# Will this change to a Trainium2 kernel pass its check?

The kernel runs 3 model parts in a row (retnet, hunyuan, clip) on the 8 cores of one Trainium2 chip. It is written with Tile and Bass and kept as a source tree under src/, which a build step joins into one file. The check builds it, runs it in the instruction-level simulator with the race detector on, and compares the outputs with a reference. The source before the change passes.

## The change

~~~diff
--- a/src/hunyuan/config.py
+++ b/src/hunyuan/config.py
@@ -20,16 +20,17 @@
     }
 ORDER_QKV = """
 qk0 apply2 apply3 norm1 turn2 mo4 rs4 qkv2 apply4 qk1 mo5 rs5 norm2 qkv3 apply5 turn4 qk2 norm3
-qkv4 norm4 own qkv5 qk3 norm5 max1 qk4 qk5 modo
+qkv4 norm4 own qkv50 qk3 qkv51 norm5 max1 qk4 qk5 modo
 """
+QKV_CUT = 6
 ORDER_HEADS = """
 S00 S01 S02 warm3 R0 S10 S11 S12 E00 R1 M200 E01 M210 M201 E02 M211 M202 E10 M212 E11 V00 R2 M300 E12 V01 M310 M301
 E20 M311 V02 M302 E21 M312 V10 V11 R3 E22 V12 X0 E30 V20 E31 V21 E32 V22 V30 V31 V32 X1
 """
-ORDER_OUTPUT = "text kv0 kn0 kv1 kn1 vecs gateo base warm2 mix0 warm5 mix1 gain share open o0 o4 o8"
+ORDER_OUTPUT = "text kv0 kn0 kv1 kn1 vecs gain share gateo base warm4 mix0 warm2 mix1 open o0 o4 o8"
 ORDER_CROSS = """
-cq0 bco cq1 cn0 cs0 cq2 cn1 cs1 cq3 cn2 ct0 late cs2 cv0 cn3 ct1 cs3 cv1 ct2 modx land warm2 tx0 cv2 ct3
-co0 cv3 tx5 co5 tx8 warm1 co8
+cq0 bco cq1 cn0 cs0 cq2 cn1 cs1 cq3 cn2 ct0 late cs2 cv0 cn3 ct1 cs3 modx cv1 ct2 land warm2 tx0 cv2 ct3
+co0 cv3 tx5 co5 tx8 warm1 modf co8
 """
 PARTS = {0: 5, 5: 8, 8: KT}
 
--- a/src/hunyuan/ffn.py
+++ b/src/hunyuan/ffn.py
@@ -9,15 +9,17 @@
     L.s3 = L.keep("s3", [P, KT, 2], BF)
     two_parts(L, L.s3, L.modT[:, KT:2 * KT])
 @scoped
-def prepare_up(L):
-    nc, s3 = L.nc, L.s3
-    bps, L.bup = L.bank("bup", [P, HT, 2]), L.keep("bup", [P, HT])
+def shift_up(L):
+    L.bup_ps = L.bank("bup", [P, HT, 2])
     for kt in range(KT):
-        w = L.wup.row(kt)
-        products(L, [(bps[:, ht, :], w[:, 128 * ht:128 * ht + 128], s3[:, kt, :], ht == 0 and kt == 0, kt == KT - 1)
+        products(L, [(L.bup_ps[:, ht, :], L.wup.row(kt)[:, 128 * ht:128 * ht + 128], L.s3[:, kt, :], ht == 0 and kt == 0, kt == KT - 1)
                      for ht in range(HT)])
+@scoped
+def scale_up(L):
+    nc, L.bup = L.nc, L.keep("bup", [P, HT])
+    for kt in range(KT):
         nc.vector.tensor_scalar(L.wup.row(kt), L.wup.row(kt), L.modT[:, 2 * KT + kt:2 * KT + kt + 1], None, ALU.mult)
-    nc.vector.tensor_reduce(L.bup[:], bps[:], AXX, ALU.add)
+    nc.vector.tensor_reduce(L.bup[:], L.bup_ps[:], AXX, ALU.add)
     nc.vector.tensor_tensor(L.bup[:], L.bup[:], L.vec["b_up"], ALU.add)
 GATE_TILES = 3
 def own_features(L, engine):
--- a/src/hunyuan/layer.py
+++ b/src/hunyuan/layer.py
@@ -11,8 +11,8 @@
     centre, co_part, cq_group, cq_norm, cross_scores, cross_turn, cross_values, deviation, squares, turn_mix2,
 )
 from src.hunyuan.ffn import (
-    DOWN_COLS, down_empty, down_finish, down_matmul, down_sum, own_gate, prepare_up, residual_rows, split_gate, split_shift,
-    up_first, up_second,
+    DOWN_COLS, down_empty, down_finish, down_matmul, down_sum, own_gate, residual_rows, scale_up, shift_up, split_gate,
+    split_shift, up_first, up_second,
 )
 from src.hunyuan.loads import (
     EARLY, bias_rows, head_rows, plan_cond, plan_down, plan_late_vectors, plan_o, plan_square, plan_text, plan_up, plan_wmod,
@@ -98,7 +98,7 @@
     "open": loads_go_on, "o": o_group,
     "cq": cq_group, "bco": output_bias, "cn": cq_norm, "cs": cross_scores, "ct": cross_turn, "late": lambda L: L.stream.later("w_up", plan_up(L), L.Vall),
     "cv": cross_values, "tx": turn_mix2, "co": co_part,
-    "modx": lambda L: modulate(L, L.wm345, COLS[0:KT], L.heads_block, L.m345, "mod345"), "land": land,
+    "modx": lambda L: modulate(L, L.wm345, COLS[0:KT], L.heads_block, L.m345, "mod345"), "land": land, "modf": ffn_modulation,
 }
 def take_rows(L, handover, y):
     L.y, L.before = y, handover
@@ -119,7 +119,7 @@
     L.wcq, L.wco = square(L, {"w_cq": 4, "w_cq_late": 2}), square(L, {"w_co": 6})
     plan_cq, plan_co = plan_square(L, L.wcq, "w_cq", cut=2), plan_square(L, L.wco, "w_co")
     L.wm345, plan_m345 = plan_wmod(L, "w_mod345", 33 * 128, 33 * 128, pieces=3)
-    L.stream.prefetch("cross", [plan_o(L, slice(EARLY, None)), plan_cq, plan_co[:3], L.gate, plan_m345, plan_co[3:]])
+    L.stream.prefetch("cross", [plan_o(L, slice(EARLY, None)), plan_cq, L.gate, plan_co[:3], plan_m345, plan_co[3:]])
 def output(L):
     residual_tiles(L)
     run(L, ORDER_OUTPUT, STEPS)
@@ -133,17 +133,16 @@
     for i, (k0, k1) in enumerate(((0, 3), (3, KT))):
         block.share(L.cAll[0][:, :, k0:k1, :], L.cT[:, 0, k0:k1, :], f"first{i}")
     squares(L)
+    shift_up(L)
     deviation(L)
     block.share(L.rall[:], L.rstd[:], "rstd")
     block.share(L.cAll[1][:], L.cT[:, 1, :, :], "second")
     L.stream.later("w_down", plan_down(L), L.rall)
     L.nc.scalar.preload_act_table(ACTF.Gelu_apprx_tanh)
     ffn_tiles(L)
-    ffn_modulation(L)
-    prepare_up(L)
-    own_gate(L)
+    scale_up(L)
 def up(L):
-    up_first(L, lambda: residual_rows(L))
+    up_first(L, lambda: (own_gate(L), residual_rows(L)))
     L.recv = [L.take("recv", "recv", [P, 8, SL], BF) for _ in range(NT)]
     for ht in range(HT):
         up_second(L, ht)
--- a/src/hunyuan/qkv.py
+++ b/src/hunyuan/qkv.py
@@ -4,7 +4,7 @@
 from src.common.products import product, turn
 from src.common.tiles import spread
 from src.hunyuan.attention import early_max
-from src.hunyuan.config import D, E, KT, NT, SL
+from src.hunyuan.config import D, E, KT, NT, QKV_CUT, SL
 @scoped
 def ln_moments(L, tt):
     st = L.st[tt] = L.lnst.next()
@@ -32,14 +32,15 @@
             scale, shift = L.mod01[:, KT + kt:KT + kt + 1], L.mod01[:, kt:kt + 1]
             affine(L, act, L.hT[:, kt, 128 * tt:128 * (tt + 2)], tpv[:, kk, :], scale, shift)
 @scoped
-def qkv_matmul(L, tt):
-    qk, vv = L.bank("qk", [P, 2, SL]), L.bank("v", [P, SL])
-    for kt in range(KT):
+def qkv_matmul(L, tt, half=None):
+    if not half:
+        L.acc[tt] = L.bank("qk", [P, 2, SL]), L.bank("v", [P, SL])
+    qk, vv = L.acc[tt]
+    for kt in {None: range(KT), 0: range(0, QKV_CUT), 1: range(QKV_CUT, KT)}[half]:
         lhs, ends = L.hT[:, kt, 128 * tt:128 * tt + 128], kt == KT - 1
         for i in range(2):
             product(L, qk[:, i, :], [(lhs, L.wqkv[i][:, kt, :])], opens=i == 0 and kt == 0, closes=ends, shared=True)
-        product(L, vv[:], [(lhs, L.wqkv[2][:, kt, :])], opens=kt == 0, closes=ends)
-    L.acc[tt] = qk, vv
+        product(L, vv[:], [(lhs, L.wqkv[2][:, kt, :])], opens=kt == 0, closes=ends, shared=half is not None)
 @scoped
 def qkv_norm(L, tt):
     add = L.nc.vector.tensor_tensor
--- a/src/hunyuan/text.py
+++ b/src/hunyuan/text.py
@@ -21,11 +21,11 @@
     z = L.ztext.next()
     bias = L.bckv[:].rearrange("p (a e) -> p a e", e=E)
     L.nc.vector.tensor_tensor(z[:], kv[:].rearrange("p a (h e) -> p (a h) e", e=E), bias, ALU.add)
-    L.nc.gpsimd.tensor_copy(L.vc[:, i, :, 0:E], z[:, 2:4, :])
+    L.nc.vector.tensor_copy(L.vc[:, i, :, 0:E], z[:, 2:4, :])
     L.kz[i] = z
 @scoped
 def text_norm(L, i):
-    L.kn[i] = rms_heads(L, L.kz[i][:, 0:2, :], L.zntext.next()[:, 0:2, :])
+    L.kn[i] = rms_heads(L, L.kz[i][:, 0:2, :], L.zntext.next()[:, 0:2, :], L.nc.vector)
 @scoped
 def text_gain(L):
     tq = L.bank("textk", [P, 2, 2, 128], BF)
--- a/src/schedule.py
+++ b/src/schedule.py
@@ -6,7 +6,7 @@
 from src.retnet import layer as retnet
 BETWEEN = """
 r:x3 h:w0 h:begin0 h:small0 h:sq0 r:D0 r:X5 r:x2 r:x4 r:x5 r:n2 r:U2 h:index h:cond0 r:D1 h:mod0 r:F0 r:t2 r:n3 r:U3
-h:mod1 h:wo0 r:D2 h:mod2 r:F1 r:t3 r:n4 h:mod3 h:mo0 r:U4 h:store0 h:heads0 h:early0 h:bias0 r:D3 h:gains0 r:F2 r:t4 r:n5 h:mo1 r:U5
+h:mod1 h:wo0 r:D2 h:mod2 r:F1 r:t3 r:n4 h:mod3 h:mo0 r:U4 h:store0 h:heads0 h:early0 h:bias0 r:D3 h:gains0 r:t4 r:F2 r:n5 h:mo1 r:U5
 """
 LAST = """
 h:store1 h:tables0 h:rs0 h:rs1 r:D4 h:apply0 h:apply1 r:t5 h:finish0 r:D5 r:F3 h:turn0 r:F4 h:mo2 h:rs2
~~~

## Review

The diff splits qkv5, reorders output and cross steps, and splits prepare_up into shift_up and scale_up. Which files does src/ hold?

~~~text
$ wc -l src/*
     1 src/NAME
   206 src/build.py
   122 src/clip/attention.py
    78 src/clip/config.py
    40 src/clip/exchanges.py
    58 src/clip/ffn.py
    88 src/clip/layer.py
    76 src/clip/loads.py
    57 src/clip/norm.py
    34 src/clip/output.py
    84 src/clip/plan.py
    87 src/clip/project.py
    98 src/clip/start.py
    61 src/common/arena.py
    66 src/common/arms.py
    25 src/common/dry.py
    32 src/common/exchange.py
    47 src/common/handover.py
    21 src/common/machine.py
   158 src/common/memory.py
    14 src/common/names.py
    46 src/common/norms.py
    27 src/common/order.py
   208 src/common/planner.py
    27 src/common/products.py
    29 src/common/relay.py
     9 src/common/softmax.py
    80 src/common/stream.py
    21 src/common/tiles.py
    29 src/common/vectors.py
    47 src/hunyuan/attention.py
    34 src/hunyuan/config.py
    88 src/hunyuan/cross.py
    86 src/hunyuan/ffn.py
   178 src/hunyuan/layer.py
    63 src/hunyuan/loads.py
    70 src/hunyuan/mod.py
    33 src/hunyuan/output.py
    78 src/hunyuan/plan.py
    69 src/hunyuan/qkv.py
    37 src/hunyuan/text.py
    24 src/main.py
    44 src/retnet/config.py
    59 src/retnet/ffn.py
    62 src/retnet/layer.py
    42 src/retnet/loads.py
    78 src/retnet/plan.py
    35 src/retnet/project.py
    42 src/retnet/retention.py
   145 src/retnet/start.py
    44 src/retnet/stats.py
    38 src/schedule.py
  3325 total
~~~

The listing shows src/ has 3325 lines, with hunyuan/layer.py at 178 lines as the body of the changed layer. What do the steps and stream orders in lines 81 to 160 do, from the step table to the feed-forward start?

~~~text
$ cat -n src/hunyuan/layer.py | sed -n '81,160p'
81	    split_gate(L)
82	    split_shift(L)
83	def land(L):
84	    own_tiles(L)
85	    L.cross_block = open_block(L, [*L.cAll, L.rall, L.x2tok], "first0 first1 second rstd x2tok")
86	STEPS = {
87	    "w": first_weights, "small": small_loads, "wo": second_weights, "sq": first_square, "store": store_early, "begin": begin, "heads": lambda L, _: head_tiles(L), "tables": begin_norm, "cond": lambda L, _: silu_cond(L),
88	    "early": lambda L, _: turn_early_vectors(L), "bias": lambda L, _: spread_qkv_bias(L),
89	    "gains": lambda L, _: turn_head_vectors(L),
90	    "mod": modulate_first,
91	    "finish": finish_first, "mo": ln_moments, "rs": ln_rstd, "apply": ln_apply,
92	    "turn": turn_tiles, "qkv": qkv_matmul, "norm": qkv_norm, "own": share_own_rows, "index": read_index,
93	    "modo": lambda L: modulate(L, L.wm2, COLS[0:KT], L.heads_block, L.m2, "mod2"), "qk": qk_turn, "max": early_max,
94	    "E": exp_scores, "V": weigh_values, "M": maxima, "S": last_max, "R": max_row, "X": send_mix,
95	    "warm": lambda L, n: L.warm(n), "text": text_turn,
96	    "kv": text_kv, "kn": text_norm, "vecs": turn_vectors, "gateo": lambda L: finish_mod(L, L.m2[:], 0, 1),
97	    "base": residual_base, "mix": turn_mix, "gain": text_gain, "share": text_share,
98	    "open": loads_go_on, "o": o_group,
99	    "cq": cq_group, "bco": output_bias, "cn": cq_norm, "cs": cross_scores, "ct": cross_turn, "late": lambda L: L.stream.later("w_up", plan_up(L), L.Vall),
100	    "cv": cross_values, "tx": turn_mix2, "co": co_part,
101	    "modx": lambda L: modulate(L, L.wm345, COLS[0:KT], L.heads_block, L.m345, "mod345"), "land": land,
102	}
103	def take_rows(L, handover, y):
104	    L.y, L.before = y, handover
105	def project(L):
106	    attention_tiles(L)
107	    exchanged_tiles(L)
108	    L.heads_block = open_block(
109	        L, [L.m2, L.m345, L.xown, L.Kall, L.Vall, *L.mixg], "mod2 mod345 xown keys values mix0 mix1 sent_keys sent_values")
110	    L.stream.hold([L.before.landed[NT - 1]])
111	    for tt in range(2, NT):
112	        L.before.store(tt)
113	    L.stream.prefetch("text", [plan_text(L), plan_late_vectors(L)])
114	    text_tiles(L)
115	    run(L, ORDER_QKV, STEPS)
116	def attention(L):
117	    run(L, ORDER_HEADS, STEPS)
118	    L.gate = L.stream.gate("keys_sent")
119	    L.wcq, L.wco = square(L, {"w_cq": 4, "w_cq_late": 2}), square(L, {"w_co": 6})
120	    plan_cq, plan_co = plan_square(L, L.wcq, "w_cq", cut=2), plan_square(L, L.wco, "w_co")
121	    L.wm345, plan_m345 = plan_wmod(L, "w_mod345", 33 * 128, 33 * 128, pieces=3)
122	    L.stream.prefetch("cross", [plan_o(L, slice(EARLY, None)), plan_cq, plan_co[:3], L.gate, plan_m345, plan_co[3:]])
123	def output(L):
124	    residual_tiles(L)
125	    run(L, ORDER_OUTPUT, STEPS)
126	def cross(L):
127	    L.x2T = L.xpT
128	    cross_tiles(L)
129	    run(L, ORDER_CROSS, STEPS)
130	def second_norm(L):
131	    block = L.cross_block
132	    centre(L)
133	    for i, (k0, k1) in enumerate(((0, 3), (3, KT))):
134	        block.share(L.cAll[0][:, :, k0:k1, :], L.cT[:, 0, k0:k1, :], f"first{i}")
135	    squares(L)
136	    deviation(L)
137	    block.share(L.rall[:], L.rstd[:], "rstd")
138	    block.share(L.cAll[1][:], L.cT[:, 1, :, :], "second")
139	    L.stream.later("w_down", plan_down(L), L.rall)
140	    L.nc.scalar.preload_act_table(ACTF.Gelu_apprx_tanh)
141	    ffn_tiles(L)
142	    ffn_modulation(L)
143	    prepare_up(L)
144	    own_gate(L)
145	def up(L):
146	    up_first(L, lambda: residual_rows(L))
147	    L.recv = [L.take("recv", "recv", [P, 8, SL], BF) for _ in range(NT)]
148	    for ht in range(HT):
149	        up_second(L, ht)
150	    L.handover = Handover(L, "handover.second", NT, SL)
151	    L.down_block = L.handover.open([f"{n}{tt}" for n in ("recv", "rows") for tt in range(NT)], also=L.recv)
152	SPARE = NT - 1
153	def down(L, host):
154	    for tt in range(NT):
155	        if tt == SPARE:
156	            yield Cost(("pe", 0.0))
157	            host.plan.phase(0)
158	        part = L.part.next()
159	        for i, cols in enumerate(DOWN_COLS):
160	            ends = i == len(DOWN_COLS) - 1
~~~

Lines 81 to 160 of src/hunyuan/layer.py showed the step table and second_norm calling ffn_tiles, ffn_modulation, prepare_up and own_gate in that order. Which tiles do own_gate, split_shift, up_first and up_second in src/hunyuan/ffn.py take and read?

~~~text
$ cat -n src/hunyuan/ffn.py | sed -n '1,80p'
1	import concourse.bass as bass
2	from src.common.names import ACTF, ALU, AXX, BF, P
3	from src.common.order import scoped
4	from src.common.products import product, products, summed, turn
5	from src.common.tiles import rows, spread
6	from src.hunyuan.config import D, HALF, HT, KT, OWN, SL
7	from src.hunyuan.mod import two_parts
8	def split_shift(L):
9	    L.s3 = L.keep("s3", [P, KT, 2], BF)
10	    two_parts(L, L.s3, L.modT[:, KT:2 * KT])
11	@scoped
12	def prepare_up(L):
13	    nc, s3 = L.nc, L.s3
14	    bps, L.bup = L.bank("bup", [P, HT, 2]), L.keep("bup", [P, HT])
15	    for kt in range(KT):
16	        w = L.wup.row(kt)
17	        products(L, [(bps[:, ht, :], w[:, 128 * ht:128 * ht + 128], s3[:, kt, :], ht == 0 and kt == 0, kt == KT - 1)
18	                     for ht in range(HT)])
19	        nc.vector.tensor_scalar(L.wup.row(kt), L.wup.row(kt), L.modT[:, 2 * KT + kt:2 * KT + kt + 1], None, ALU.mult)
20	    nc.vector.tensor_reduce(L.bup[:], bps[:], AXX, ALU.add)
21	    nc.vector.tensor_tensor(L.bup[:], L.bup[:], L.vec["b_up"], ALU.add)
22	GATE_TILES = 3
23	def own_features(L, engine):
24	    core = L.m.index(engine)
25	    return core * KT // 8 - core // 7, (core * KT % 8) * (SL // KT) + core // 7 * 128
26	def split_gate(L):
27	    L.m5 = L.keep("m5", [P, GATE_TILES, 2], BF)
28	    first, _ = own_features(L, L.nc.vector)
29	    two_parts(L, L.m5, L.modT[:, bass.ds(first + 3 * KT, GATE_TILES)])
30	@scoped
31	def own_gate(L):
32	    ps = L.bank("gate", [P, 4, 128])
33	    for i in range(GATE_TILES):
34	        product(L, ps[:, i, :], [(L.m5[:, i, j:j + 1].to_broadcast([P, 128]), L.ident[:]) for j in range(2)])
35	    _, at = own_features(L, L.nc.scalar)
36	    L.nc.scalar.copy(L.gsl[:], rows(ps[:])[:, bass.ds(at, SL)])
37	@scoped
38	def residual_rows(L):
39	    gb = L.keep("gb5", [P, KT])
40	    L.nc.vector.tensor_tensor(gb[:], L.modT[:, 3 * KT:4 * KT], L.vec["b_down"], ALU.mult)
41	    xb = L.take("xb", "xb", [P, KT, OWN], BF)
42	    L.nc.vector.tensor_tensor(xb[:], L.x2T[:], spread(gb[:], OWN), ALU.add)
43	    for m0, m1 in ((0, 6), (6, KT)):
44	        tp = L.bank("x2", [P, 8, 128], BF)
45	        turn(L, [(tp[0:OWN, m - m0, :], xb[:, m, :]) for m in range(m0, m1)])
46	        L.nc.scalar.copy(L.x2rows[:, 128 * m0:128 * m1], rows(tp[0:OWN, 0:m1 - m0, :]))
47	    L.cross_block.send(L.x2tok[:], L.x2rows[:], "x2tok", rearrange="R (t j) (S n) -> S (R j) t n", sizes={"j": 16, "n": SL})
48	def _up_term(L, hf, ht, kt):
49	    return L.wup.row(kt)[:, 128 * ht:128 * ht + 128], L.cAll[hf][:, :, kt, :]
50	def _up_finish(L, up, hf, ht):
51	    u = L.u3.next()
52	    L.nc.vector.tensor_tensor(u[:], up[:], L.rall[:, :, HALF * hf:HALF * hf + HALF], ALU.mult)
53	    dst = L.hid[:, ht, 3 * hf:3 * hf + 3, :].rearrange("p i (r j) -> p r i j", r=8)
54	    L.nc.scalar.activation(dst, u[:].rearrange("p r (i j) -> p r i j", j=16), ACTF.Gelu_apprx_tanh, bias=L.bup[:, ht:ht + 1])
55	@scoped
56	def up_first(L, meanwhile):
57	    ups = [L.bank("up", [P, 8, HALF]) for _ in range(HT)]
58	    for kt in range(KT):
59	        for ht in range(HT):
60	            product(L, ups[ht][:], [_up_term(L, 0, ht, kt)], opens=kt == 0, closes=kt == KT - 1)
61	    meanwhile()
62	    for ht in range(HT):
63	        _up_finish(L, ups[ht], 0, ht)
64	@scoped
65	def up_second(L, ht):
66	    _up_finish(L, summed(L, "up", [P, 8, HALF], [_up_term(L, 1, ht, kt) for kt in range(KT)]), 1, ht)
67	DOWN_COLS = slice(0, 512), slice(512, 1024), slice(1024, D)
68	@scoped
69	def down_matmul(L, host, tt, cols):
70	    n, d = cols.stop - cols.start, host.bank("mm", [P, 512])
71	    product(L, d[:, 0:n], [(L.hid[:, ht, tt, :], L.wdn.row(ht)[:, cols]) for ht in range(HT)])
72	    return d
73	@scoped
74	def down_empty(L, tt, d, part, cols):
75	    L.nc.scalar.copy(part[:, cols], d[:, 0:cols.stop - cols.start])
76	    if cols is DOWN_COLS[-1]:
77	        L.down_block.send(L.recv[tt][:], part[:], f"recv{tt}", rearrange="R p (S n) -> S p R n", sizes={"n": SL})
78	@scoped
79	def down_sum(L, host, tt):
80	    return summed(host, "t", [P, SL], [(L.ident[:], L.recv[tt][:, c, :]) for c in range(8)])
~~~

The step table ties names to functions, and the placement of tiles was not shown there. Where in src/hunyuan/plan.py are the residual, cross, own and feed-forward tiles created, and in which memory areas?

~~~text
$ cat -n src/hunyuan/plan.py | sed -n '1,78p'
1	from src.common.arena import Tenant
2	from src.common.machine import Layer
3	from src.common.names import BF, F32, P
4	from src.common.products import keep_warm
5	from src.common.tiles import filled
6	from src.hunyuan.config import D, E, EPS, H, HALF, HT, KT, M_TXT, NT, OWN, SL, T
7	PER_TILE = "st xn acc qn kn kz wqkv squared weights turned"
8	class Hunyuan(Layer):
9	    def __init__(self, m, ins, out):
10	        super().__init__(m, Tenant(m.arena, "hunyuan"), ins, out)
11	        for name in PER_TILE.split():
12	            setattr(self, name, {})
13	    def keep(self, name, shape, dtype=F32):
14	        return self.take("keep", name, shape, dtype)
15	    def warm(self, n):
16	        keep_warm(self, self.bank("warm", [P, 512]), self.ones, n)
17	def modulation_tiles(L):
18	    L.m01, L.m2, L.m345 = (L.keep(f"mall{n}", [P, 8, n]) for n in (22, 11, 33))
19	def constants(L):
20	    L.ones = filled(L.nc.vector, L.keep("ones", [P, 512], BF), 1.0)
21	    L.eps = filled(L.nc.vector, L.keep("eps", [P, 1]), EPS)
22	    L.modT, L.gsl = L.keep("modT", [P, 66]), L.keep("gsl", [P, SL])
23	def head_tiles(L):
24	    nc = L.nc
25	    L.qT, L.kT = (L.take("qkv", n, [P, 2, T], BF) for n in ("qT", "kT"))
26	    L.V = L.take("qkv", "V", [P, NT, 2, E + 1], BF)
27	    nc.gpsimd.memset(L.qT[64:128, :, :], 0.0)
28	    nc.gpsimd.memset(L.kT[64:128, :, :], 0.0)
29	    nc.gpsimd.memset(L.kT[96:97, :, :], 1.0)
30	    nc.gpsimd.memset(L.V[:, :, :, E:E + 1], 1.0)
31	def exchanged_tiles(L):
32	    take, ring = (lambda *how: L.take("heads", *how)), (lambda *how: L.mem.ring("heads", *how))
33	    L.Kall = take("Kall", [P, 8, 2, M_TXT], BF)
34	    L.Vall = take("Vall", [P, 8, 2, 2, E + 1], BF)
35	    L.mixg = [take(f"mixg{hf}", [HALF, 8, SL], BF) for hf in range(2)]
36	    L.ztext, L.zntext = ring("ztext", [P, 4, E], F32, 2), ring("zntext", [P, 4, E], BF, 2)
37	    L.xown = take("xown", [OWN, 8, *L.before.slot], L.before.dtype)
38	    L.u = ring("u", [P, 4, OWN], F32, 2)
39	def norm_tiles(L):
40	    L.xh = L.mem.ring("norm", "xh", [P, D], BF, 4)
41	    L.lnst = L.mem.ring("keep", "lnst", [P, 3], F32, 4)
42	    L.triples = filled(L.nc.vector, L.keep("triples", [P, 6 * -(-KT // 2) * 2]), P // 2)
43	def qkv_tiles(L):
44	    L.hT = L.take("hT", "hT", [P, KT, T], BF)
45	    L.z, L.zn = L.mem.ring("z", "z", [P, 4, E], F32, 3), L.mem.ring("z", "zn", [P, 4, E], BF, 4)
46	    L.sq, L.ss = L.mem.ring("keep", "sq", [P, E], BF, 2), L.mem.ring("keep", "ss", [P, 4], F32, 4)
47	def attention_tiles(L):
48	    ring = L.mem.ring
49	    L.pt, L.mix = ring("scores", "pt", [P, NT, 384], BF, 3), ring("scores", "mix", [P, 3, SL], BF, 2)
50	    L.neg, L.negb = ring("keep", "neg", [P, 3, 2], F32, 4), ring("keep", "negb", [P, 3], BF, 4)
51	    L.rec = ring("keep", "rec", [P, 3], F32, 2)
52	    L.units = [{"id": (hf, h), "neg": L.neg.next()} for hf in range(2) for h in range(2)]
53	    for hf in range(2):
54	        L.units[2 * hf]["mix"] = L.units[2 * hf + 1]["mix"] = L.mix.next()
55	def residual_tiles(L):
56	    L.xpT, L.x1T = (L.take("residual", n, [P, KT, OWN]) for n in ("xpT", "x1T"))
57	    L.x1b, L.mixT = (L.take(n, n, [P, KT, OWN], BF) for n in ("x1b", "mixT"))
58	def cross_tiles(L):
59	    L.qc = L.take("own", "qc", [E, H, OWN], BF)
60	    take, ring = (lambda *how: L.take("cross", *how)), (lambda *how: L.mem.ring("cross", *how))
61	    L.p, L.cpt = ring("p", [OWN, 4, M_TXT], BF, 2), ring("cpt", [P, 8, OWN], BF, 2)
62	    L.mix2, L.mix2T = take("mix2", [OWN, H, E], BF), take("mix2T", [P, KT, OWN], BF)
63	    L.q2 = ring("q2", [E, 4, OWN], BF, 2)
64	    L.x2b, L.csq = take("x2b", [P, KT, OWN], BF), take("csq", [P, 2, KT, HALF], BF)
65	    L.cneg, L.crec = (L.mem.ring("keep", n, [OWN, 4], F32, 2) for n in ("cneg", "crec"))
66	    L.rq = L.keep("rq", [OWN, H])
67	def own_tiles(L):
68	    L.rstd = L.take("rstd", "rstd", [P, OWN])
69	    L.cT = L.take("own", "cT", [P, 2, KT, HALF], BF)
70	    L.x2rows = L.take("own", "x2rows", [OWN, D], BF)
71	    L.rall = L.take("own", "rall", [P, 8, OWN])
72	    L.x2tok = L.take("x2tok", "x2tok", [P, NT, SL], BF)
73	    L.cAll = [L.take("gathered", "cAll", [P, 8, KT, HALF], BF) for _ in range(2)]
74	def ffn_tiles(L):
75	    ring = L.mem.ring
76	    L.hid = L.take("hid", "hid", [P, HT, NT, P], BF)
77	    L.part, L.u3 = ring("part", "part", [P, D], BF, 3), ring("up", "u3", [P, 8, HALF], F32, 3)
78	    L.gated, L.o = ring("down", "gated", [P, SL], F32, 2), ring("o", "o", [P, SL], BF, NT)
~~~

keep, bank and take were used, and where they place a tile was not shown. What do lines 81 to 158 of src/common/memory.py do about banks, lifetimes and warm?

~~~text
$ cat -n src/common/memory.py | sed -n '81,158p'
81	98272   7680   clip.w_o              hunyuan.up        clip.layers
82	105952  7680   clip.recv             hunyuan.down      clip.layers
83	113632  25600  clip.w_down           clip.layers       clip.layers
84	139232  19456  clip.softmax          clip.start        clip.layers
85	160096  15360  clip.yall             hunyuan.up        clip.layers
86	175456 1536   clip.heads_a          hunyuan.down      clip.layers
87	211680 1152   clip.vown_a           hunyuan.down      clip.layers
88	176992 7040   clip.heads            clip.start        clip.layers
89	184032  3200   clip.x                clip.start        clip.layers
90	187232  6400   clip.hid              clip.start        clip.layers
91	193888  5120   clip.koth             hunyuan.down      clip.layers
92	199520  7680   clip.y                clip.start        clip.layers
93	207200  4480   clip.norm2            clip.start        clip.layers
94	"""
95	BANKS = """
96	retnet.v       0 7 6 0 0 0
97	retnet.g       5 4 3 2 2 6
98	retnet.qk      2 1 2 6 1 3
99	retnet.pre     0 5
100	retnet.st      2 7 1 7 5 7 2 4
101	retnet.mix     0 4 5 3 4 1
102	retnet.mixT    5 3 4 6 6 0
103	retnet.o       1 7 5 7 6 7
104	retnet.x1      5 3 2 3 2 7
105	retnet.u       4 5
106	retnet.hidT    1 6 6 6 6 6
107	retnet.d       0 1 2 3
108	retnet.sum     7
109	
110	hunyuan.cond   7
111	hunyuan.mod    7 7 3
112	hunyuan.bqkv   6
113	hunyuan.heads  7
114	hunyuan.vec    6
115	hunyuan.turn   0 1 2
116	hunyuan.qk     3 4
117	hunyuan.v      5 6
118	hunyuan.turnqk 7
119	hunyuan.max    0 1 2 3 4 5 0 1 2 0 1 5
120	hunyuan.half   0 1
121	hunyuan.exp    2 4
122	hunyuan.row    7
123	hunyuan.pv     6
124	hunyuan.text   0 1
125	hunyuan.kv     4 5
126	hunyuan.textk  6
127	hunyuan.xown   1 2
128	hunyuan.mix    3
129	hunyuan.o      0 1 2
130	hunyuan.cq     0 1
131	hunyuan.cqn    2
132	hunyuan.cs     3 4 7 3 0 1 4 7
133	hunyuan.cturn  5
134	hunyuan.cpv    6
135	hunyuan.mix2   2
136	hunyuan.co     0 1 7
137	hunyuan.mean   3
138	hunyuan.var    4
139	hunyuan.gate   5
140	hunyuan.bup    7
141	hunyuan.up     0 1 2 3 4 5
142	hunyuan.x2     6 7
143	hunyuan.warm   6 7 6 6 6 6
144	
145	clip.mm        0 1 2
146	clip.s         3 4
147	clip.t         6 7 5
148	"""
149	AREAS = {name: (int(lo), int(size), STAGES.index(a), STAGES.index(b))
150	         for lo, size, name, a, b in (line.split() for line in PLAN.splitlines() if line)}
151	TURNS = {kind: [int(b) for b in banks] for kind, *banks in (line.split() for line in BANKS.splitlines() if line)}
152	def check():
153	    for name, (lo, size, a, b) in AREAS.items():
154	        assert 0 <= lo and lo + size <= END and lo % 32 == 0 and a <= b, name
155	        for other, (lo2, size2, a2, b2) in AREAS.items():
156	            apart = lo + size <= lo2 or lo2 + size2 <= lo or b < a2 or b2 < a
157	            assert other == name or apart, (name, other)
158	    assert all(0 <= b < 8 for banks in TURNS.values() for b in banks)
~~~

Line 141 gives kind up the banks 0 to 5 and line 139 gives gate bank 5, while the change moves own_gate inside up_first; bup and the second x2 share bank 7 (lines 140, 142). How does src/common/arena.py hand out and release memory?

~~~text
$ cat -n src/common/arena.py | sed -n '1,61p'
1	from src.common.memory import AREAS, END, TURNS, check
2	from src.common.names import BF, F32, U16
3	BANK = 2048
4	def width(shape, dtype):
5	    size = 2 if dtype in (BF, U16) else 4
6	    for n in shape[1:]:
7	        size *= n
8	    return -(-size // 32) * 32
9	class Arena:
10	    def __init__(self, tc, stack):
11	        check()
12	        self.sbuf = stack.enter_context(tc.sbuf_pool(name="arena", bufs=1))
13	        self.psum = stack.enter_context(tc.psum_pool(name="banks", bufs=1))
14	        self.serial, self.turns = 0, dict.fromkeys(TURNS, 0)
15	    def area(self, name):
16	        return Area(self, name, *AREAS[name][:2])
17	    def place(self, name, shape, dtype, offset):
18	        self.serial += 1
19	        assert offset + width(shape, dtype) <= END, name
20	        return self.sbuf.tile(shape, dtype, name=f"{name}_{self.serial}", offset=offset)
21	    def bank(self, kind, shape, dtype):
22	        self.serial += 1
23	        turn, self.turns[kind] = self.turns[kind], self.turns[kind] + 1
24	        bank, name = TURNS[kind][turn % len(TURNS[kind])], kind.replace(".", "_")
25	        return self.psum.tile(shape, dtype, name=f"{name}_{self.serial}", offset=BANK * bank)
26	class Area:
27	    def __init__(self, arena, name, start, size):
28	        self.arena, self.name, self.start, self.size = arena, name, start, size
29	        self.taken = 0
30	    def at(self, name, shape, dtype, offset=0):
31	        assert offset + width(shape, dtype) <= self.size, (self.name, name, offset, self.size)
32	        return self.arena.place(name, shape, dtype, self.start + offset)
33	    def take(self, name, shape, dtype):
34	        offset, self.taken = self.taken, self.taken + width(shape, dtype)
35	        return self.at(name, shape, dtype, offset)
36	    def ring(self, name, shape, dtype, n):
37	        offset, size = self.taken, width(shape, dtype)
38	        self.taken += n * size
39	        return Ring(self, name, [offset + k * size for k in range(n)], shape, dtype)
40	class Ring:
41	    def __init__(self, area, name, places, shape, dtype):
42	        self.area, self.name, self.places, self.shape, self.dtype, self.turn = area, name, places, shape, dtype, 0
43	    def next(self, shape=None):
44	        place, self.turn = self.places[self.turn % len(self.places)], self.turn + 1
45	        return self.area.at(self.name, shape or self.shape, self.dtype, place)
46	class Tenant:
47	    def __init__(self, arena, layer):
48	        self.arena, self.layer, self.areas = arena, layer, {}
49	    def area(self, name):
50	        full = name if name in AREAS else f"{self.layer}.{name}"
51	        if full not in self.areas:
52	            self.areas[full] = self.arena.area(full)
53	        return self.areas[full]
54	    def take(self, area, name, shape, dtype=F32):
55	        return self.area(area).take(name, shape, dtype)
56	    def at(self, area, name, shape, dtype=F32, offset=0):
57	        return self.area(area).at(name, shape, dtype, offset)
58	    def ring(self, area, name, shape, dtype, n):
59	        return self.area(area).ring(name, shape, dtype, n)
60	    def bank(self, kind, shape, dtype=F32):
61	        return self.arena.bank(f"{self.layer}.{kind}", shape, dtype)
~~~

src/common/arena.py line 25 places each bank tile at an explicit offset of a PSUM pool. What do the pages in docs say about tiles with explicit offsets, overlapping tiles and releases?

~~~text
$ grep -rnE 'offset=|overlap|release|evict' docs
(library or docs, not printed)
~~~

Line 57 of src/hunyuan/ffn.py allocates HT up tiles, so HT decides whether bank 5 is taken while own_gate runs. What are HT, KT and the constants in src/hunyuan/config.py?

~~~text
$ cat -n src/hunyuan/config.py | sed -n '1,34p'
1	from src.common.names import ALL_AXES, P
2	T, D, H, E = 768, 1408, 16, 88
3	KT = D // P
4	NT = T // P
5	M_TXT, D_TXT = 256, 1024
6	HID = 6144 // 8
7	HT = HID // P
8	SL = D // 8
9	OWN = T // 8
10	HALF = OWN // 2
11	SCALE = 0.106600358
12	EPS = 1e-6
13	def input_shard_spec():
14	    cols, rows, vec = (None, ALL_AXES), (ALL_AXES, None), (ALL_AXES,)
15	    return {
16	        "cond": cols, "w_mod": rows,
17	        "w_q": cols, "w_k": cols, "w_v": cols, "b_q": vec, "b_k": vec, "b_v": vec,
18	        "w_ck": cols, "w_cv": cols, "b_ck": vec, "b_cv": vec,
19	        "w_up": cols, "b_up": vec, "w_down": rows,
20	    }
21	ORDER_QKV = """
22	qk0 apply2 apply3 norm1 turn2 mo4 rs4 qkv2 apply4 qk1 mo5 rs5 norm2 qkv3 apply5 turn4 qk2 norm3
23	qkv4 norm4 own qkv5 qk3 norm5 max1 qk4 qk5 modo
24	"""
25	ORDER_HEADS = """
26	S00 S01 S02 warm3 R0 S10 S11 S12 E00 R1 M200 E01 M210 M201 E02 M211 M202 E10 M212 E11 V00 R2 M300 E12 V01 M310 M301
27	E20 M311 V02 M302 E21 M312 V10 V11 R3 E22 V12 X0 E30 V20 E31 V21 E32 V22 V30 V31 V32 X1
28	"""
29	ORDER_OUTPUT = "text kv0 kn0 kv1 kn1 vecs gateo base warm2 mix0 warm5 mix1 gain share open o0 o4 o8"
30	ORDER_CROSS = """
31	cq0 bco cq1 cn0 cs0 cq2 cn1 cs1 cq3 cn2 ct0 late cs2 cv0 cn3 ct1 cs3 cv1 ct2 modx land warm2 tx0 cv2 ct3
32	co0 cv3 tx5 co5 tx8 warm1 co8
33	"""
34	PARTS = {0: 5, 5: 8, 8: KT}
~~~

The configuration gives HID 768 and P divides it into HT = 6, so six up tiles fill banks 0 to 5. The docs hits pointed to docs/trainium-docs/programming-models/02-tile.md lines 48 to 61 on tile offsets, where overlapping tiles get waits. Which waits does a later tile get, and what happens to a read of the earlier tile that follows it in program order?

~~~text
$ cat -n docs/trainium-docs/programming-models/02-tile.md | sed -n '44,68p'
(library or docs, not printed)
~~~

Line 48 of 02-tile.md says a placed tile's first write waits for the last use of the tiles written before it on its bytes; line 62 names a deadlock of the compile for a single instruction whose input tile and output tile share bytes. Does src/main.py fix the instruction order, or may Tile's scheduler reorder engines?

~~~text
$ cat -n src/main.py | sed -n '1,24p'
1	from contextlib import ExitStack
2	from src import schedule
3	from src.clip.config import input_shard_spec as spec_clip
4	from src.clip.plan import Clip
5	from src.common.machine import Machine
6	from src.hunyuan.config import input_shard_spec as spec_hunyuan
7	from src.hunyuan.plan import Hunyuan
8	from src.retnet.config import input_shard_spec as spec_retnet
9	from src.retnet.plan import RetNet
10	LAYERS = (("retnet", RetNet, spec_retnet), ("hunyuan", Hunyuan, spec_hunyuan), ("clip", Clip, spec_clip))
11	def input_shard_spec():
12	    return {f"{name}_{k}": v for name, _, spec in LAYERS for k, v in spec().items()}
13	def tile_stack_retnet_hunyuan_clip_b_kernel(tc, ins, outs):
14	    with ExitStack() as stack:
15	        m = Machine(tc, stack)
16	        stack.enter_context(tc.manual_schedule())
17	        layers = []
18	        for (name, layer, _), out in zip(LAYERS, outs):
19	            mine = {k[len(name) + 1:]: v for k, v in ins.items() if k.startswith(name + "_")}
20	            layers.append(layer(m, mine, out))
21	        R, H, C = layers
22	        schedule.first_layer(R, H)
23	        schedule.second_layer(R, H, C)
24	        schedule.third_layer(H, C)
~~~

src/main.py line 16 opens manual_schedule with no engine list. What do the docs pages say about the order in which Tile's scheduler issues instructions, priorities and manual_schedule?

~~~text
$ grep -rnE 'manual_schedule|program order|priority|reorder' docs/trainium-docs/programming-models
(library or docs, not printed)
~~~

The docs hits pointed to 02-tile.md line 184 onwards, which says each engine then issues in written order, so the wait of gate for the sixth up tile decides. The gate hazard in bank 5 rests on lines read so far, and the reordered cross and second_norm steps are a further place for hazards. Which banks, engines and tiles do cs, cv, co, squares and deviation in src/hunyuan/cross.py use around modx, modf and bup?

~~~text
$ cat -n src/hunyuan/cross.py | sed -n '18,88p'
18	                sums.append((acc[0:m, i, :], L.wcq.row(kt)[:, c0:c0 + m], L.x1b[:, kt, :], i == 0 and kt == 0, kt == KT - 1))
19	    products(L, sums)
20	    hs = slice(4 * g, 4 * g + 4)
21	    L.nc.vector.tensor_tensor(L.qc[0:E, hs, :], acc[0:E, :, :], spread(L.heads["b_cq"][:, hs], OWN), ALU.add)
22	    L.squared[g] = L.q2.next()
23	    L.nc.scalar.activation(L.squared[g][:], L.qc[0:E, hs, :], ACTF.Square)
24	@scoped
25	def cq_norm(L, g):
26	    ss = L.bank("cqn", [OWN, 4])
27	    for i in range(4):
28	        product(L, ss[:, i:i + 1], [(L.squared[g][:, i, :], L.ones[0:E, 0:1])])
29	    rsqrt_act(L, L.rq[:, 4 * g:4 * g + 4], ss[:], 1.0 / E, L.eps[0:OWN])
30	@scoped
31	def cross_scores(L, g):
32	    neg, sc = L.cneg.next(), []
33	    for i in range(0, 4, 2):
34	        s = L.bank("cs", [OWN, 2, M_TXT])
35	        for k in range(2):
36	            h = 4 * g + i + k
37	            product(L, s[:, k, :], [(L.qc[0:E, h, :], L.Kall[0:E, h // 2, h % 2, :])])
38	        negated_max(L, neg[:, i:i + 2], s[:])
39	        sc.append(s)
40	    L.nc.vector.tensor_tensor(neg[:], neg[:], L.rq[:, 4 * g:4 * g + 4], ALU.mult)
41	    p = L.weights[g] = L.p.next()
42	    for i in range(4):
43	        h = 4 * g + i
44	        exponents(L, p[:, i, :], sc[i // 2][:, i % 2, :], bias=neg[:, i:i + 1], scale=L.rq[:, h:h + 1])
45	@scoped
46	def cross_turn(L, g):
47	    tp = L.bank("cturn", [P, 8, OWN], BF)
48	    turn(L, [(tp[:, 2 * i + k, :], L.weights[g][:, i, 128 * k:128 * k + 128]) for i in range(4) for k in range(2)])
49	    L.turned[g] = L.cpt.next()
50	    L.nc.vector.tensor_copy(L.turned[g][:], tp[:])
51	@scoped
52	def cross_values(L, g):
53	    pv, pt = L.bank("cpv", [OWN, 4, E + 1]), L.turned[g]
54	    for i in range(4):
55	        h = 4 * g + i
56	        product(L, pv[:, i, :], [(pt[:, 2 * i + k, :], L.Vall[:, h // 2, k, h % 2, :]) for k in range(2)])
57	    weighted_means(L, L.mix2[:, 4 * g:4 * g + 4, :], pv, L.crec.next()[:], E)
58	@scoped
59	def turn_mix2(L, m0):
60	    tp, m1 = L.bank("mix2", [P, 8, OWN], BF), PARTS[m0]
61	    turn_blocks(L, tp, rows(L.mix2[:]), range(m0, m1))
62	    L.nc.vector.tensor_copy(L.mix2T[:, m0:m1, :], tp[:, 0:m1 - m0, :])
63	@scoped
64	def co_part(L, k0):
65	    k1 = PARTS[k0]
66	    if k0 == 0:
67	        L.co_ps = [L.bank("co", [P, 4, OWN]) for _ in range(3)]
68	    for g in range(0, KT, 4):
69	        n, acc = min(4, KT - g), L.co_ps[g // 4]
70	        products(L, [(acc[:, mm, :], L.wco.row(kt)[:, 128 * (g + mm):128 * (g + mm) + 128], L.mix2T[:, kt, :],
71	                      mm == 0 and kt == 0, kt == KT - 1) for mm in range(n) for kt in range(k0, k1)])
72	        if k1 == KT:
73	            L.nc.vector.tensor_tensor(L.x2T[:, g:g + n, :], acc[:, 0:n, :], L.x1T[:, g:g + n, :], ALU.add)
74	            L.nc.scalar.copy(L.x2b[:, g:g + n, :], L.x2T[:, g:g + n, :])
75	@scoped
76	def centre(L):
77	    mean = L.bank("mean", [P, OWN])
78	    feature_sum(L, mean[:], L.ones, [L.x2b[:, m, :] for m in range(KT)])
79	    for hf in range(2):
80	        ts = slice(HALF * hf, HALF * hf + HALF)
81	        centred(L, L.cT[:, hf, :, :], mean[:, ts].unsqueeze(1).to_broadcast([P, KT, HALF]), L.x2T[:, :, ts], D)
82	def squares(L):
83	    L.nc.vector.tensor_tensor(L.csq[:], L.cT[:], L.cT[:], ALU.mult)
84	@scoped
85	def deviation(L):
86	    var = L.bank("var", [P, OWN])
87	    feature_sum(L, var[:], L.ones, [L.csq[:, :, m, :] for m in range(KT)])
88	    rsqrt_act(L, L.rstd[:], var[:], 1.0 / D, L.eps[:])
~~~

The deciding point is gate on bank 5 behind the sixth up tile. Does the build refuse the kernel for that cycle?

## Verdict

1. The change moves own_gate from second_norm into the meanwhile of up_first (src/hunyuan/ffn.py lines 56 to 63). Before, gate was written and copied before the up tiles were taken.
2. HT is 6 (config.py lines 6, 7), so up_first holds banks 0 to 5 (memory.py line 141). gate is bank 5 (line 139), at a fixed offset (arena.py line 25).
3. 02-tile.md line 48: the first write of gate waits for the last use of the sixth up tile, the vector read in _up_finish, written after meanwhile.
4. main.py line 16 fixes written order on every engine. The scalar copy to gsl (ffn.py line 36) waits for gate and precedes every Gelu of up_first (line 54). u3 is a ring of 3 (plan.py line 77), so the vector product for ht = 3 waits for the Gelu of ht = 0, behind that copy. The read of the sixth up tile comes later: a cycle.
5. bup holds bank 7 from shift_up to the reduce in scale_up; var is 4 and x2 comes later: closed. modx on bank 3 follows ct1, after the cs1 exponents (cross.py line 44): closed.
6. Open: the gate place on the load queue, early share, and t4 before F2. They weigh less than the cycle, which should stop the build.

Forecast: deadlock.

## The check

~~~text
tile_stack_retnet_hunyuan_clip_b.py: 50 modules, 3173 lines
E   concourse.bass_interp.DeadlockException: Deadlock detected!
E   Tile hunyuan_gate_705_4438 (needed by I-4439, InstMatmult from src/common/products.py:4) is waiting for a slot of tag 'offset=10240 bytes=2048 bufs=1 align_bytes=32' of pool 'banks' (bufs=1); all of that tag's slots are held by hunyuan_up_704_4370.
E   Tile u3_713_4477 (needed by I-4478, InstTensorTensor from src/hunyuan/ffn.py:54) is waiting for a slot of tag 'offset=106848 bytes=1536 bufs=1 align_bytes=32' of pool 'arena' (bufs=1); all of that tag's slots are held by u3_710_4468.
E   If the tiles on a line above must be live at the same time, raise bufs= for their tag or give some of them another tag.
E   If tiles on the same bytes must be live at the same time, give one of them other bytes, for example with offset= or a larger ring window.
Core 0 deadlocked waiting for tile slot hunyuan_gate_705_4438 (space=PSUM, bytes=262144, tag=Some("offset=10240 bytes=2048 bufs=1 align_bytes=32_banks_98")) in I-4439
Core 0 deadlocked waiting for tile slot u3_713_4477 (space=SB, bytes=196608, tag=Some("offset=106848 bytes=1536 bufs=1 align_bytes=32_arena_95")) in I-4478
(cores stuck: [0]; every core's waits and its program are in check.log)
1 failed
~~~

## Finding the cause

The output confirmed the cycle: gate waits for the bank at offset 10240, held by an up tile, and u3 waits for its ring. Which kinds in src/common/memory.py use bank 7 or 6 after second_norm, and how does the gate line read there?

~~~text
$ grep -rnE '^hunyuan\.(gate|bup|up|x2|warm|var|mean) ' src/common/memory.py
137:hunyuan.mean   3
138:hunyuan.var    4
139:hunyuan.gate   5
140:hunyuan.bup    7
141:hunyuan.up     0 1 2 3 4 5
142:hunyuan.x2     6 7
143:hunyuan.warm   6 7 6 6 6 6
~~~

The output named gate and u3 as the two waiting tiles and gave no other. In the changed src/hunyuan/layer.py, what stands between scale_up and the banks that up takes?

~~~text
$ cat -n src/hunyuan/layer.py | sed -n '126,177p'
126	def cross(L):
127	    L.x2T = L.xpT
128	    cross_tiles(L)
129	    run(L, ORDER_CROSS, STEPS)
130	def second_norm(L):
131	    block = L.cross_block
132	    centre(L)
133	    for i, (k0, k1) in enumerate(((0, 3), (3, KT))):
134	        block.share(L.cAll[0][:, :, k0:k1, :], L.cT[:, 0, k0:k1, :], f"first{i}")
135	    squares(L)
136	    shift_up(L)
137	    deviation(L)
138	    block.share(L.rall[:], L.rstd[:], "rstd")
139	    block.share(L.cAll[1][:], L.cT[:, 1, :, :], "second")
140	    L.stream.later("w_down", plan_down(L), L.rall)
141	    L.nc.scalar.preload_act_table(ACTF.Gelu_apprx_tanh)
142	    ffn_tiles(L)
143	    scale_up(L)
144	def up(L):
145	    up_first(L, lambda: (own_gate(L), residual_rows(L)))
146	    L.recv = [L.take("recv", "recv", [P, 8, SL], BF) for _ in range(NT)]
147	    for ht in range(HT):
148	        up_second(L, ht)
149	    L.handover = Handover(L, "handover.second", NT, SL)
150	    L.down_block = L.handover.open([f"{n}{tt}" for n in ("recv", "rows") for tt in range(NT)], also=L.recv)
151	SPARE = NT - 1
152	def down(L, host):
153	    for tt in range(NT):
154	        if tt == SPARE:
155	            yield Cost(("pe", 0.0))
156	            host.plan.phase(0)
157	        part = L.part.next()
158	        for i, cols in enumerate(DOWN_COLS):
159	            ends = i == len(DOWN_COLS) - 1
160	            yield Cost(("pe", 0.0029 * (cols.stop - cols.start)), bank="mm", rank=6 if tt == SPARE else 1,
161	                       sets=("made", tt) if ends else None)
162	            d = down_matmul(L, host, tt, cols)
163	            host.plan.later(Cost(("act", 0.6), rank=1, sets=("recv", tt) if ends else None, lag=4.5 + min(tt, 3)),
164	                            partial(down_empty, L, tt, d, part, cols))
165	            if ends:
166	                host.plan.later(Cost(("pool", 0.0), rank=1, sets=("sent", tt)), lambda: None)
167	def finish(L, host):
168	    for tt in range(NT):
169	        yield Cost(("pe", 0.75), bank="t", needs=[("recv", tt)], rank=0)
170	        total = down_sum(L, host, tt)
171	        host.plan.later(Cost(("dve", 0.8), sets=("landed", tt), lag=5.0, rank=0), partial(down_finish, L, tt, total))
172	        if tt == SPARE:
173	            host.plan.later(Cost(("dve", 0.0), sets="finished", rank=0), lambda: None)
174	    yield Cost(("pool", 0.0), join=True)
175	    L.stream.hold(L.recv)
176	    yield Cost(("pool", 0.1), needs=[("v", 0, "b")], sets="settled")
177	    L.handover.all_sent()
~~~

Lines 137 to 143 of src/common/memory.py show gate on bank 5, which is also one of the banks of up, and second_norm ends with scale_up, which reads bup on bank 7 out before own_gate. Which lines of src/schedule.py run clip work around second_norm and up, and in which order?

~~~text
$ grep -rnE '\.(cross|second_norm|up|down|output|attention|start|project|finish)\b|clip|loads' src/schedule.py
1:from src.clip import layer as clip
16:    retnet.start(R)
17:    retnet.attention(R)
26:    hunyuan.project(H)
28:    hunyuan.attention(H)
29:    hunyuan.output(H)
30:    hunyuan.cross(H)
31:    hunyuan.second_norm(H)
32:    clip.prefetch(C)
33:    hunyuan.up(H)
34:    clip.prepare(C)
37:        return lambda C: [("finish", hunyuan.finish(H, C)), ("down", hunyuan.down(H, C))]
38:    clip.both_layers(C, before(H), before(Dry()), H.handover)
~~~

src/schedule.py lines 31 to 34 run second_norm, then clip.prefetch, then up, then clip.prepare, so up_first follows scale_up. Bank 7 holds bup until the reduce in scale_up and then the second x2 tile, written after own_gate. Does the kernel build and pass with gate on bank 7?

The message names gate (PSUM offset 10240, which is 5 x 2048, bank 5) waiting for a slot held by an up tile, and a u3 tile waiting for its slot. up_first takes HT = 6 up tiles on banks 0 to 5 and calls meanwhile before any _up_finish. The changed line up_first(L, lambda: (own_gate(L), residual_rows(L))) puts own_gate there. Its matmul waits for the vector read of the sixth up tile. Under manual_schedule the copy to gsl stands before the Gelu of ht = 0 on the scalar engine; u3 has 3 slots, so the vector product of ht = 3 waits for that Gelu and never lets the sixth read run. Bank 7 is free then: bup is reduced in scale_up, and the second x2 tile is written after gate.

~~~diff
--- a/src/common/memory.py
+++ b/src/common/memory.py
@@ -136,7 +136,7 @@
 hunyuan.co     0 1 7
 hunyuan.mean   3
 hunyuan.var    4
-hunyuan.gate   5
+hunyuan.gate   7
 hunyuan.bup    7
 hunyuan.up     0 1 2 3 4 5
 hunyuan.x2     6 7
~~~

The build should find no cycle, because gate waits for the bup reduce, written earlier on the vector engine, and the second x2 tile waits for the copy to gsl, written earlier on the scalar engine. The check likely passes; the load queue and the reordered steps showed no second fault so far.

~~~text
tile_stack_retnet_hunyuan_clip_b.py: 50 modules, 3173 lines
Relative error of output 0 in the simulator: 4.580e-03
Relative error of output 1 in the simulator: 5.369e-03
Relative error of output 2 in the simulator: 6.714e-03
1 passed
~~~

## Why

In src/hunyuan/ffn.py, up_first takes six up tiles on banks 0 to 5 and calls meanwhile before _up_finish reads them. The change put own_gate there, while src/common/memory.py kept its gate tile on bank 5. The build stopped with a deadlock: gate waited for a slot held by an up tile, and a u3 tile for one held by an earlier u3. Moving only gate, to bank 7, made the check pass, which ties the failure to the shared bank; the runs do not isolate the link through the gsl copy and the Gelu. In these runs, gate on bank 5 failed when written between the up products and their reads and held when copied out before the up tiles were taken; in the later place it held on bank 7.

Read before the verdict: src/hunyuan/layer.py:81-160, src/hunyuan/ffn.py:1-80, src/hunyuan/plan.py:1-78, src/common/memory.py:81-158, src/common/arena.py:1-61, src/hunyuan/config.py:1-34, docs/trainium-docs/programming-models/02-tile.md:44-68, src/main.py:1-24, src/hunyuan/cross.py:18-88.
